# Will this change to a Trainium2 kernel pass its check?

The kernel runs 3 model parts in a row (vith, minicpm2, bitnet) on the 8 cores of one Trainium2 chip. It is written with Tile and Bass and kept as a source tree under src/, which a build step joins into one file. The check builds it, runs it in the instruction-level simulator with the race detector on, and compares the outputs with a reference. The source before the change passes.

## The change

~~~diff
--- a/src/bitnet/plan.py
+++ b/src/bitnet/plan.py
@@ -9,11 +9,11 @@
 ENTRIES = [
     ("b_kraw", (128, PAIRS, DIM), BF16, "v_qkv", "v_mlp"),
     ("b_kt", (128, PAIRS, PAST), BF16, "v_attn", "b_attn"),
-    ("b_v", (128, PAIRS, DIM), BF16, "m_c", "b_attn"),
-    ("b_wqkv", (128, TILES, QKV), BF16, "m_c", "b_attn"),
-    ("b_wo", (128, TILES, OUT_COLS), BF16, "b_attn", "b_attn"),
-    ("b_wgate", (128, TILES, HIDDEN), BF16, "b_mlp", "tail"),
-    ("b_wup", (128, TILES, HIDDEN), BF16, "b_mlp", "tail"),
+    ("b_v", (128, PAIRS, DIM), BF16, "m_ab", "b_attn"),
+    ("b_wqkv", (128, TILES, QKV), BF16, "m_ab", "b_attn"),
+    ("b_wo", (128, TILES, OUT_COLS), BF16, "b_attn", "b_oproj"),
+    ("b_wgate", (128, TILES, HIDDEN), BF16, "b_oproj", "tail"),
+    ("b_wup", (128, TILES, HIDDEN), BF16, "b_oproj", "tail"),
     ("b_wdown", (HID, CORES * HID_TILES, OUT_COLS), BF16, "b_mlp", "end"),
     ("b_trig", (128, 2), BF16, "start", "v_qkv"),
     ("b_sgn", (128, 2), F32, "start", "v_qkv"),
@@ -24,9 +24,9 @@
     ("b_ht", (128, TILES, SEQS), BF16, "b_attn", "tail"),
     ("b_xtok", (MINE, WIDTH), BF16, "m_c", "b_attn"),
     ("b_xs", (SEQS, OUT_COLS), BF16, "m_ab", "tail"),
-    ("b_x1s", (SEQS, OUT_COLS), F32, "b_attn", "end"),
+    ("b_x1s", (SEQS, OUT_COLS), F32, "b_oproj", "end"),
     ("b_qkv", (SEQS, QKV), BF16, "b_attn", "b_attn"),
-    ("b_mine", (MINE, CORES * QKV), BF16, "b_attn", "b_mlp"),
+    ("b_mine", (MINE, CORES * QKV), BF16, "m_c", "b_mlp"),
     ("b_t", (128, QKV * CORES // DIM, MINE), BF16, "b_attn", "b_attn"),
     ("b_q", (128, HEADS, MINE), BF16, "b_attn", "b_attn"),
     ("b_k", (128, KV, MINE), F32, "b_attn", "b_attn"),
@@ -37,8 +37,8 @@
     ("b_pt", (128, COLS), BF16, "b_attn", "b_attn"),
     ("b_pn", (1, COLS), BF16, "b_attn", "b_attn"),
     ("b_mnew", (128, COLS), F32, "b_attn", "b_attn"),
-    ("b_mix", (128, HEADS, MINE), BF16, "b_attn", "b_mlp"),
-    ("b_y", (SEQS, OUT_COLS), BF16, "b_attn", "b_attn"),
+    ("b_mix", (128, HEADS, MINE), BF16, "b_attn", "b_oproj"),
+    ("b_y", (SEQS, OUT_COLS), BF16, "b_oproj", "b_oproj"),
     ("b_relu", (SEQS, HIDDEN), F32, "b_mlp", "tail"),
     ("b_hid", (SEQS, HIDDEN), BF16, "b_mlp", "tail"),
     ("b_hidt", (HID, HID_TILES * SEQS), BF16, "b_mlp", "end"),
@@ -55,13 +55,13 @@
 KV_END = Q_COLS + KV_COLS
 KEYS = [Load("b_kraw", _pairs("bitnet_k_past"), "v_qkv", cut=6)]
 LOADS = [
-    Load("b_wqkv", _tiles("bitnet_w_q"), "m_c", _part(0, Q_COLS), cut=5),
-    Load("b_wqkv", _tiles("bitnet_w_k"), "m_c", _part(Q_COLS, KV_END)),
-    Load("b_wqkv", _tiles("bitnet_w_v"), "m_c", _part(KV_END, QKV)),
-    Load("b_v", _pairs("bitnet_v_past"), "m_c", cut=6),
+    Load("b_wqkv", _tiles("bitnet_w_q"), "m_ab", _part(0, Q_COLS), cut=5),
+    Load("b_wqkv", _tiles("bitnet_w_k"), "m_ab", _part(Q_COLS, KV_END)),
+    Load("b_wqkv", _tiles("bitnet_w_v"), "m_ab", _part(KV_END, QKV)),
+    Load("b_v", _pairs("bitnet_v_past"), "m_ab", cut=6),
     Load("b_wo", _tiles("bitnet_w_o"), "b_attn", cut=5),
-    Load("b_wgate", _tiles("bitnet_w_gate"), "b_mlp", cut=5),
-    Load("b_wup", _tiles("bitnet_w_up"), "b_mlp", cut=5),
+    Load("b_wgate", _tiles("bitnet_w_gate"), "b_oproj", cut=5),
+    Load("b_wup", _tiles("bitnet_w_up"), "b_oproj", cut=5),
     Load("b_wdown", _tiles("bitnet_w_down", HID), "b_mlp", cut=8),
 ]
 
--- a/src/common/matmul.py
+++ b/src/common/matmul.py
@@ -22,10 +22,12 @@
         yield
     while filled:
         evacuate()
-def warm(k, bank, count):
-    for _ in range(count):
-        mm = k.nc.tensor.matmul(k.bank(bank, 128, 512), lhsT=k.sb["ident"][:], rhs=k.sb["filler"][:], start=True, stop=True)
-    k.pe.mark(mm)
-    k.finish(pe=[bank, "ident", "filler"])
-    yield
+def warm(k, bank, steps, count):
+    for step in range(steps):
+        for _ in range(count):
+            mm = k.nc.tensor.matmul(k.bank(bank, 128, 512), lhsT=k.sb["ident"][:], rhs=k.sb["filler"][:], start=True, stop=True)
+        k.pe.mark(mm)
+        if step == steps - 1:
+            k.finish(pe=[bank, "ident", "filler"])
+        yield
 
--- a/src/common/vectors.py
+++ b/src/common/vectors.py
@@ -15,12 +15,17 @@
             return slice(at, at + rows)
         at += rows
     raise KeyError(name)
-def load(k, engine):
-    rows = k.sb["vec_rows"]
-    k.nc.vector.memset(rows[:], 0.0)
-    for name, n, width in ROWS:
-        c = column(name)
-        engine.dma_start(rows[c.start : c.stop, 0:width], k.ins[name][:].rearrange("(r w) -> r w", w=width))
+def load(k):
+    rows, act, landed = k.sb["vec_rows"], k.nc.scalar, k.tc.alloc_semaphore("vectors")
+    done = {(landed, 16 * len(ROWS)): [rows[:]]}
+    with k.tc.tile_critical(name="vectors_load", done=done):
+        for name, n, width in ROWS:
+            c = column(name)
+            act.dma_start(rows[c.start : c.stop, 0:width], k.ins[name][:].rearrange("(r w) -> r w", w=width)).then_inc(landed, 16)
+def clear(k):
+    k.dve.mark(k.nc.vector.memset(k.sb["vec_rows"][:], 0.0))
+    k.finish(dve=["vec_rows"])
+    yield
 def turn(k, bank):
     ps = k.bank16(bank, 128, TOTAL)
     v = k.pe.mark(k.nc.tensor.transpose(ps, k.sb["vec_rows"][0:TOTAL, :], k.sb["ident"][0:TOTAL, 0:TOTAL]))
--- a/src/main.py
+++ b/src/main.py
@@ -7,7 +7,7 @@
 from src.minicpm2 import plan as minicpm2
 from src.schedule import STAGES, run
 from src.vith import plan as vith
-RECEIVERS = ("v_hall", "v_rs", "m_hall", "m_rs", "b_hall", "b_mine", "b_xs", "b_hidall", "b_outall")
+RECEIVERS = ("v_hall", "v_rs", "m_hall", "m_rs", "b_hall", "b_mine", "b_xs", "b_hidall", "b_outall", "m_rowsall")
 def input_shard_spec():
     return {**vith.SHARDS, **minicpm2.SHARDS, **bitnet.SHARDS}
 def tile_stack_vith_minicpm2_bitnet_kernel(tc, ins, outs):
--- a/src/minicpm2/attention.py
+++ b/src/minicpm2/attention.py
@@ -33,6 +33,8 @@
             store = sb[f"m_pt{n}"][:, j, 0 : i + 1, at - part.first : at - part.first + rows]
             units.append(attention.Unit(rows, at + rows, _score(k, j, at, rows), TILE_STARTS[0 : i + 1], store))
         mixes[len(units) - 1] = _mix(k, part, j)
+    if 2 in heads:
+        k.dve.mark(k.nc.vector.memset(sb[f"m_mix2{n}"][64:128, :], 0.0))
     yield from attention.run(k, units, sb["m_p"], sb["m_stat"], mixes, by_act=lambda u: u % 3 != 2)
     banks, names = attention.banks(units), [f"m_pt{n}", "m_p", "m_stat"]
     k.finish(
--- a/src/minicpm2/config.py
+++ b/src/minicpm2/config.py
@@ -4,7 +4,8 @@
 TILE_OF = [*range(10), 0, 1]
 HEADS = 3
 DIM = 64
-HID = 120
+HIDDEN = 480
+HID_STARTS = (0, 128, 256, 352)
 HID_TILES = 4
 SCALE = 0.125
 DAMP = 0.194
--- a/src/minicpm2/mlp.py
+++ b/src/minicpm2/mlp.py
@@ -2,7 +2,7 @@
 from src.common.hw import ALU, FN, LN_EXP
 from src.common.matmul import pipeline
 from src.common.section import wait
-from src.minicpm2.config import HID, HID_TILES, TILES
+from src.minicpm2.config import HID_STARTS, HID_TILES, TILES
 BANKS = (0, 1)
 def gate_up(k, part, lo=0, hi=HID_TILES, every=None, lag=0):
     nc, sb, n = k.nc, k.sb, part.name
@@ -10,7 +10,7 @@
     each = min(hi - lo, 512 // part.count // 2 * 2)
     jobs = [(m, w) for m in range(lo, hi, each) for w in ("m_wgate", "m_wup")]
     groups = [
-        (HID, part.count, [[(sb[w][:, t, i * HID : (i + 1) * HID], h[:, :, t, :]) for t in range(TILES)] for i in range(m, m + each)])
+        (128, part.count, [[(sb[w][:, t, at : at + 128], h[:, :, t, :]) for t in range(TILES)] for at in HID_STARTS[m : m + each]])
         for m, w in jobs
     ]
     size, gated, multiplied = each * part.count, {}, {}
@@ -33,6 +33,11 @@
         return k.dve, multiplied[m]
     yield from pipeline(k, groups, BANKS, take, every, lag)
     k.finish(pe=[*BANKS, "m_wgate", "m_wup", f"m_hall{n}"], act=[*BANKS, "m_gate"], dve=[*BANKS, "m_gate", f"m_hid{n}"])
+def clear(k):
+    k.dve.mark(k.nc.vector.memset(k.sb["m_wdown"][0:32, HID_TILES - 1, :], 0.0))
+    k.dve.mark(k.nc.vector.memset(k.sb["m_wo2"][64:128, :], 0.0))
+    k.finish(dve=["m_wdown", "m_wo2"])
+    yield
 def down(k, part, lo=0, hi=TILES):
     sb, n = k.sb, part.name
     yield from partial.project(
--- a/src/minicpm2/output.py
+++ b/src/minicpm2/output.py
@@ -9,6 +9,10 @@
     yield from rows.turn(k, _rows(k, part), k.sb[f"m_y{part.name}"][:], banks)
 def store(k, part):
     exchange.rows_everywhere(k, k.dram["m_out"][:, :], _rows(k, part), (part,))
-def to_dram(k):
-    k.nc.sync.dma_start(k.outs[1][:, :], k.dram["m_out"][:, :])
+def to_dram(k, *parts):
+    rows = slice(parts[0].first, parts[-1].end)
+    k.nc.sync.dma_start(k.outs[1][rows, :], k.dram["m_out"][rows, :])
+def store_last(k, part):
+    exchange.gather(k, k.sb["m_rowsall"][:], _rows(k, part))
+    k.nc.sync.dma_start(k.outs[1][part.cols, :].rearrange("(r n) f -> n r f", n=part.width), k.sb["m_rowsall"][:])
 
--- a/src/minicpm2/plan.py
+++ b/src/minicpm2/plan.py
@@ -1,7 +1,7 @@
 from src.common.hw import BF16, CORES, F32, MESH, TOKENS
 from src.common.parts import THIRDS
 from src.common.stream import Load
-from src.minicpm2.config import DIM, HEADS, HID, HID_TILES, PART_TILES, TILES, WIDTH
+from src.minicpm2.config import DIM, HEADS, HIDDEN, HID_TILES, PART_TILES, TILES, WIDTH
 SHARDS = {
     **{f"minicpm2_w_{n}": (None, MESH) for n in ("q", "k", "v", "gate", "up")},
     **{f"minicpm2_w_{n}": (MESH, None) for n in ("o", "down")},
@@ -9,11 +9,11 @@
 PARTS = (HEADS + 2) * DIM
 ENTRIES = [
     ("m_wqkv", (128, TILES, PARTS), BF16, "v_qkv", "m_c"),
-    ("m_wo01", (128, WIDTH), BF16, "v_attn", "b_attn"),
-    ("m_wo2", (64, WIDTH), BF16, "v_attn", "b_attn"),
-    ("m_wgate", (128, TILES, HID * HID_TILES), BF16, "v_attn", "b_mlp"),
-    ("m_wup", (128, TILES, HID * HID_TILES), BF16, "v_attn", "b_mlp"),
-    ("m_wdown", (HID, HID_TILES, WIDTH), BF16, "v_attn", "b_mlp"),
+    ("m_wo01", (128, WIDTH), BF16, "v_attn", "b_oproj"),
+    ("m_wo2", (128, WIDTH), BF16, "v_attn", "b_oproj"),
+    ("m_wgate", (128, TILES, HIDDEN), BF16, "v_attn", "b_mlp"),
+    ("m_wup", (128, TILES, HIDDEN), BF16, "v_attn", "b_mlp"),
+    ("m_wdown", (128, HID_TILES, WIDTH), BF16, "v_attn", "tail"),
     ("m_turn", (128, 128), BF16, "start", "m_c"),
     ("m_scale", (128, 2), F32, "start", "m_c"),
     ("m_trig", (128, 2, 4, 128), BF16, "start", "v_qkv"),
@@ -29,10 +29,11 @@
     ("m_v", (128, 5, DIM), BF16, "m_ab", "b_attn"),
     ("m_p", (128, 3, TOKENS), BF16, "v_qkv", "b_attn"),
     ("m_stat", (128, 6, 4), F32, "m_ab", "b_attn"),
+    ("m_rowsall", (32, CORES, WIDTH), BF16, "tail", "end"),
     ("m_rowsa", (12, WIDTH), BF16, "m_c", "end"),
     ("rows0", (32, WIDTH), BF16, "v_mlp", "end"),
     ("rows1", (32, WIDTH), BF16, "v_mlp", "end"),
-    ("m_gate", (HID, 512), F32, "m_ab", "b_mlp"),
+    ("m_gate", (128, 512), F32, "m_ab", "b_mlp"),
 ]
 _LIVES = {"a": ("m_ab", "m_ab"), "b": ("m_ab", "b_mlp"), "c": ("b_attn", "tail")}
 for _p in THIRDS:
@@ -41,14 +42,14 @@
     _start = "b_attn" if _n == "c" else "m_ab"
     ENTRIES += [
         (f"m_x{_n}", (128, TILES, _w), F32, "m_ab", "m_c" if _n == "a" else "tail"),
-        (f"m_h{_n}", (128, TILES, _w), BF16, "m_ab", _mlp),
+        (f"m_h{_n}", (128, TILES, _w), BF16, "m_ab" if _n == "c" else "v_mlp", _mlp),
         (f"m_hall{_n}", (128, CORES, TILES * _w), BF16, "v_mlp", _mlp),
         (f"m_pt{_n}", (128, HEADS, max(PART_TILES[_n]) + 1, _p.count), BF16, _start, _attn),
-        (f"m_mix01{_n}", (128, _p.count), BF16, _start, _attn),
-        (f"m_mix2{_n}", (DIM, _p.count), BF16, _start, _attn),
-        (f"m_part{_n}", (128, CORES, TILES * _w), BF16, _start, _mlp if _n != "a" else "m_c"),
-        (f"m_rs{_n}", (128, CORES, TILES * _w), BF16, "m_c" if _n == "c" else "v_mlp", _mlp if _n != "a" else "m_c"),
-        (f"m_hid{_n}", (HID, HID_TILES, _p.count), BF16, {"a": "m_ab", "b": "b_attn", "c": "b_mlp"}[_n], _mlp),
+        (f"m_mix01{_n}", (128, _p.count), BF16, _start, "b_oproj" if _n == "c" else _attn),
+        (f"m_mix2{_n}", (128, _p.count), BF16, _start, "b_oproj" if _n == "c" else _attn),
+        (f"m_part{_n}", (128, CORES, TILES * _w), BF16, "b_oproj" if _n == "c" else _start, _mlp if _n != "a" else "m_c"),
+        (f"m_rs{_n}", (128, CORES, TILES * _w), BF16, "b_attn" if _n == "c" else "v_mlp", _mlp if _n != "a" else "m_c"),
+        (f"m_hid{_n}", (128, HID_TILES, _p.count), BF16, {"a": "m_ab", "b": "b_attn", "c": "b_mlp"}[_n], _mlp),
         (f"m_y{_n}", (128, TILES, _w), BF16, {"a": "m_c", "b": "b_mlp", "c": "tail"}[_n], "end"),
     ]
 def _tiles(name, p=128, cols=slice(None)):
@@ -61,9 +62,10 @@
     Load("m_wqkv", _tiles("minicpm2_w_q", cols=slice(128, 192)), "v_qkv", _part(192, 256)),
     Load("m_wqkv", _tiles("minicpm2_w_v"), "v_qkv", _part(256, 320)),
     Load("m_wo01", lambda k: k.ins["minicpm2_w_o"][0:128, :], "v_attn"),
-    Load("m_wo2", lambda k: k.ins["minicpm2_w_o"][128:192, :], "v_attn"),
+    Load("m_wo2", lambda k: k.ins["minicpm2_w_o"][128:192, :], "v_attn", lambda t: t[0:64, :]),
     Load("m_wgate", _tiles("minicpm2_w_gate"), "v_attn", cut=4),
     Load("m_wup", _tiles("minicpm2_w_up"), "v_attn", cut=4),
-    Load("m_wdown", _tiles("minicpm2_w_down", HID), "v_attn", cut=4),
+    Load("m_wdown", lambda k: k.ins["minicpm2_w_down"][0:384, :].rearrange("(t p) m -> p t m", p=128), "v_attn", lambda t: t[:, 0:3, :], cut=3),
+    Load("m_wdown", lambda k: k.ins["minicpm2_w_down"][384:480, :], "v_attn", lambda t: t[32:128, 3, :]),
 ]
 
--- a/src/schedule.py
+++ b/src/schedule.py
@@ -1,26 +1,29 @@
 from src.bitnet import cache as b_cache, down as b_down, mix as b_mix, mlp as b_mlp, norms as b_norms, oproj as b_oproj, qkv as b_qkv, rope as b_rope, scores as b_scores, tables as b_tables
 from src.common import consts, vectors
+from src.common.matmul import warm
 from src.common.parts import A, B, C, V0, V1
 from src.common.section import weave
 from src.minicpm2 import attention as m_attention, mlp as m_mlp, norms as m_norms, oproj as m_oproj, output as m_output, qkv as m_qkv, tables as m_tables
 from src.vith import attention as v_attention, embed, mlp as v_mlp, norms as v_norms, oproj as v_oproj, output as v_output, qkv as v_qkv
-STAGES = ["start", "v_qkv", "v_attn", "v_mlp", "m_ab", "m_c", "b_attn", "b_mlp", "tail", "end"]
+STAGES = ["start", "v_qkv", "v_attn", "v_mlp", "m_ab", "m_c", "b_attn", "b_oproj", "b_mlp", "tail", "end"]
 def _start(k, stream):
     embed.load(k)
     embed.load_vectors(k)
+    weave(k, "vectors_clear", vectors.clear(k))
+    vectors.load(k)
     consts.build(k)
     stream.now(3)
     weave(k, "embed", embed.turn(k))
     for half in (V0, V1):
         weave(k, f"v_first{half.name}", v_norms.first(k, half))
         v_norms.share(k, half)
-    vectors.load(k, k.nc.sync)
     m_tables.load(k, k.nc.sync)
     b_tables.load(k, k.nc.sync)
     m_tables.build(k)
     weave(k, "vectors", vectors.turn(k, 3))
     for half in (V0, V1):
         weave(k, f"v_bias{half.name}", v_norms.add_bias(k, half, "vith_b_o"))
+    weave(k, "warm_start", warm(k, 3, 1, 8))
 def _vith(k, stream):
     k.stage = "v_qkv"
     weave(k, "v_qkv0", v_qkv.run(k, V0), (stream.beside(6), 0, 1))
@@ -28,20 +31,20 @@
     weave(k, "m_tables", m_tables.turn(k))
     weave(k, "b_tables", b_tables.build(k))
     k.stage = "v_attn"
-    weave(k, "v_attn0", v_attention.run(k, V0), (stream.beside(6), 0, 1))
+    weave(k, "v_attn0", v_attention.run(k, V0), (stream.beside(6), 0, 1), (warm(k, 0, 6, 3), 0, 1))
     weave(k, "v_oproj0", v_oproj.run(k, V0))
     v_oproj.share(k, V0)
-    weave(k, "v_attn1", v_attention.run(k, V1), (stream.beside(2), 0, 1))
+    weave(k, "v_attn1", v_attention.run(k, V1), (stream.beside(2), 0, 1), (warm(k, 0, 6, 3), 0, 1))
     weave(k, "v_norm0", v_norms.second(k, V0), (v_oproj.run(k, V1), 0, 1))
     v_norms.share(k, V0)
     v_oproj.share(k, V1)
-    weave(k, "b_keys", b_cache.turns(k, [(lo, min(60, lo + 8), 3 + i % 5, i % 2 == 0) for i, lo in enumerate(range(0, 60, 8))]))
+    weave(k, "b_keys", b_cache.turns(k, [(lo, min(60, lo + 8), 3 + i % 5, i % 2 == 0) for i, lo in enumerate(range(0, 60, 8))]), (m_mlp.clear(k), 4, 1))
     k.stage = "v_mlp"
-    weave(k, "v_up0", v_norms.second(k, V1), (v_mlp.up(k, V0, banks=(0, 1, 3, 4), lag=3), 0, 1), (stream.beside(5), 0, 1))
+    weave(k, "v_up0", v_norms.second(k, V1), (v_mlp.up(k, V0, banks=(0, 1, 3, 4), lag=3), 0, 1), (stream.beside(6), 0, 1))
     v_norms.share(k, V1)
     weave(k, "v_down0", v_mlp.down(k, V0), (stream.beside(3), 0, 1))
     v_oproj.share(k, V0)
-    weave(k, "v_up1", v_mlp.up(k, V1), (stream.beside(5), 0, 1))
+    weave(k, "v_up1", v_mlp.up(k, V1), (stream.beside(4), 0, 1))
     weave(k, "v_down1", v_mlp.down(k, V1), (_v0_to_m(k), 0, 1), (stream.beside(2), 0, 1))
     m_norms.share(k, A)
     m_norms.share(k, B)
@@ -55,77 +58,75 @@
     yield from m_norms.first(k, C, k.dve.count)
 def _minicpm2(k, stream):
     k.stage = "m_ab"
-    weave(k, "m_qkva", m_qkv.run(k, A), (m_norms.keep_input(k, A), 0, 1))
-    weave(k, "m_attna", m_attention.run(k, A), (m_qkv.run(k, B), 0, 1))
+    weave(k, "m_qkva", warm(k, 3, 1, 8), (m_qkv.run(k, A), 0, 1), (m_norms.keep_input(k, A), 0, 1))
+    weave(k, "m_attna", m_attention.run(k, A), (m_qkv.run(k, B), 0, 1), (stream.beside(5), 0, 1))
     weave(k, "m_oproja", m_oproj.run(k, A))
     m_oproj.share(k, A)
-    weave(k, "m_firstc", _v1_to_m(k))
+    weave(k, "m_firstc", _v1_to_m(k), (stream.beside(2), 0, 1))
     m_norms.share(k, C)
     weave(k, "m_norm2a", m_norms.second(k, A), (m_norms.keep_input(k, B), 2, 1))
     m_norms.share(k, A)
-    weave(k, "m_attnb0", m_attention.run(k, B, (0,)), (m_norms.keep_input(k, C), 0, 1))
-    weave(k, "m_gatea", m_mlp.gate_up(k, A, every=12, lag=1), (m_attention.run(k, B, (1,)), 0, 1))
+    weave(k, "m_attnb0", m_attention.run(k, B, (0,)), (m_norms.keep_input(k, C), 0, 1), (warm(k, 0, 4, 3), 0, 1))
+    weave(k, "m_gatea", m_mlp.gate_up(k, A, every=12, lag=1), (m_attention.run(k, B, (1,)), 0, 1), (stream.beside(6), 0, 1))
     weave(k, "m_downa", m_mlp.down(k, A), (m_attention.run(k, B, (2,)), 0, 1))
     m_oproj.share(k, A)
-    weave(k, "m_oprojb", m_oproj.run(k, B))
+    weave(k, "m_oprojb", m_oproj.run(k, B), (v_output.turn(k, V0, (6, 7)), 0, 1))
     m_oproj.share(k, B)
+    v_output.store(k, V0)
     k.stage = "m_c"
     weave(k, "b_first", _a_to_bitnet(k))
     b_norms.share(k)
-    weave(k, "m_qkvc", m_qkv.run(k, C), (stream.beside(7), 0, 1), (m_output.turn(k, A, (6, 7)), 1, 1))
-    weave(k, "b_keep", b_norms.keep_input(k))
+    weave(k, "m_qkvc", m_qkv.run(k, C), (m_output.turn(k, A, (6, 7)), 1, 1))
 def _a_to_bitnet(k):
     yield from m_output.finish(k, A)
     yield from b_norms.first(k, k.dve.count)
 def _bitnet(k, stream):
     k.stage = "b_attn"
-    weave(k, "b_qkv", b_qkv.run(k), (m_attention.run(k, C, (0,)), 0, 1), (stream.beside(6), 0, 1))
+    weave(k, "b_qkv", b_qkv.run(k))
     b_qkv.share(k)
+    weave(k, "m_attnc0", m_attention.run(k, C, (0,)), (v_output.turn(k, V1, (0, 1)), 1, 1), (b_norms.keep_input(k), 2, 1), (stream.beside(5), 0, 1))
+    b_norms.slices(k)
     m_output.store(k, A)
-    b_norms.slices(k)
     weave(k, "m_norm2b", m_norms.second(k, B))
     m_norms.share(k, B)
+    v_output.store(k, V1)
+    v_output.to_dram(k)
     weave(k, "b_rope", b_rope.run(k), (m_attention.run(k, C, (1,)), 0, 1))
-    weave(k, "b_scores", b_scores.run(k), (m_attention.run(k, C, (2,)), 0, 1), (stream.beside(3), 0, 1))
-    weave(k, "b_mix", b_mix.run(k), (stream.beside(2), 0, 1))
+    weave(k, "b_scores", b_scores.run(k), (m_attention.run(k, C, (2,)), 0, 1))
+    weave(k, "b_mix", b_mix.run(k))
     b_mix.share(k)
-    weave(k, "m_oprojc", m_oproj.run(k, C))
+    k.stage = "b_oproj"
+    weave(k, "m_oprojc", m_oproj.run(k, C), (stream.beside(5), 0, 1))
     m_oproj.share(k, C)
-    weave(k, "m_gateb0", m_mlp.gate_up(k, B, 0, 2, every=12))
+    weave(k, "m_gateb0", m_mlp.gate_up(k, B, 0, 2, every=12), (stream.beside(3), 0, 1))
     weave(k, "b_oproj", b_oproj.run(k))
     b_oproj.share(k)
-    weave(k, "m_gateb1", m_mlp.gate_up(k, B, 2, 4, every=12))
+    weave(k, "m_gateb1", m_mlp.gate_up(k, B, 2, 4, every=12), (stream.beside(2), 0, 1))
     weave(k, "m_norm2c", m_norms.second(k, C))
     m_norms.share(k, C)
     k.stage = "b_mlp"
-    weave(k, "b_norm2", b_norms.second(k), (m_mlp.down(k, B), 0, 1), (stream.beside(4), 0, 1))
+    weave(k, "b_norm2", b_norms.second(k), (m_mlp.down(k, B), 0, 1))
     b_norms.share(k)
     m_oproj.share(k, B)
-    weave(k, "m_gatec0", m_mlp.gate_up(k, C, 0, 2, every=12), (stream.beside(6), 0, 1))
-    weave(k, "b_gate", b_mlp.gate(k), (m_output.finish(k, B), 0, 1), (stream.beside(4), 0, 1))
-    weave(k, "b_up", b_mlp.up(k))
+    weave(k, "m_gatec0", m_mlp.gate_up(k, C, 0, 2, every=12), (stream.beside(4), 0, 1))
+    weave(k, "b_gate", b_mlp.gate(k), (m_output.finish(k, B), 0, 1))
+    weave(k, "b_up", b_mlp.up(k), (m_output.turn(k, B, (0, 1)), 0, 1))
     b_mlp.share(k)
-    weave(k, "m_gatec1", m_mlp.gate_up(k, C, 2, 4, every=12), (m_output.turn(k, B, (6, 7)), 0, 1), (stream.beside(4), 0, 1))
     m_output.store(k, B)
+    m_output.to_dram(k, A, B)
+    weave(k, "m_gatec1", m_mlp.gate_up(k, C, 2, 4, every=12), (stream.beside(4), 0, 1))
+    k.stage = "tail"
     weave(k, "b_down", b_down.run(k))
     b_down.store(k)
     weave(k, "m_downc", m_mlp.down(k, C))
     m_oproj.share(k, C)
-    k.stage = "tail"
     weave(k, "m_finc", m_output.finish(k, C))
     weave(k, "m_rowsc", m_output.turn(k, C, (6, 7)))
-    m_output.store(k, C)
-    m_output.to_dram(k)
-def _y0(k):
-    for half in (V0, V1):
-        weave(k, f"v_rows{half.name}", v_output.turn(k, half, (6, 7)))
-        v_output.store(k, half)
-    v_output.to_dram(k)
+    m_output.store_last(k, C)
 def run(k, stream):
     k.stage = "start"
     _start(k, stream)
     _vith(k, stream)
     _minicpm2(k, stream)
-    _y0(k)
     _bitnet(k, stream)
 
--- a/src/vith/plan.py
+++ b/src/vith/plan.py
@@ -38,7 +38,7 @@
         (f"v_part{_n}", (128, CORES, TILES * _w), BF16, "v_attn", "v_mlp" if _p is V0 else "m_ab"),
         (f"v_rs{_n}", (128, CORES, TILES * _w), BF16, "start", "v_mlp" if _p is V0 else "m_ab"),
         (f"v_hid{_n}", (128, HID_TILES, _p.count), BF16, "v_mlp", "v_mlp"),
-        (f"v_y{_n}", (128, TILES, _w), BF16, "v_mlp", "m_ab"),
+        (f"v_y{_n}", (128, TILES, _w), BF16, "v_mlp", "m_ab" if _p is V0 else "b_attn"),
     ]
 def _rows(name, p=128):
     return lambda k: k.ins[name][:, :].rearrange("(t p) m -> p t m", p=p)
~~~

## Review

The diff adds store_last in src/minicpm2/output.py, a new tile m_rowsall and a moved v_output.turn. Starting from the names rows0, rows1, m_rowsa and the rows helpers in the diff: which lines of src/ hold or use these row tiles, and who turns, stores and sends them?

~~~text
$ grep -rnE 'rows0|rows1|m_rows|_rows\(|rows\.turn|rows_everywhere|def gather|to_dram|def everywhere|v_out|m_out"' src
src/main.py:17:    k.dram = {"v_out": nc.dram_tensor("v_out", [512, 1280], BF16), "m_out": nc.dram_tensor("m_out", [512, 1536], BF16)}
src/minicpm2/output.py:3:def _rows(k, part):
src/minicpm2/output.py:4:    return k.sb[{"a": "m_rowsa", "b": "rows0", "c": "rows1"}[part.name]][0 : part.width, :]
src/minicpm2/output.py:9:    yield from rows.turn(k, _rows(k, part), k.sb[f"m_y{part.name}"][:], banks)
src/minicpm2/output.py:11:    exchange.rows_everywhere(k, k.dram["m_out"][:, :], _rows(k, part), (part,))
src/minicpm2/output.py:12:def to_dram(k):
src/minicpm2/output.py:13:    k.nc.sync.dma_start(k.outs[1][:, :], k.dram["m_out"][:, :])
src/minicpm2/plan.py:32:    ("m_rowsa", (12, WIDTH), BF16, "m_c", "end"),
src/minicpm2/plan.py:33:    ("rows0", (32, WIDTH), BF16, "v_mlp", "end"),
src/minicpm2/plan.py:34:    ("rows1", (32, WIDTH), BF16, "v_mlp", "end"),
src/schedule.py:6:from src.vith import attention as v_attention, embed, mlp as v_mlp, norms as v_norms, oproj as v_oproj, output as v_output, qkv as v_qkv
src/schedule.py:50:    yield from v_output.finish(k, V0)
src/schedule.py:54:    yield from v_output.finish(k, V1)
src/schedule.py:116:    weave(k, "m_rowsc", m_output.turn(k, C, (6, 7)))
src/schedule.py:118:    m_output.to_dram(k)
src/schedule.py:121:        weave(k, f"v_rows{half.name}", v_output.turn(k, half, (6, 7)))
src/schedule.py:122:        v_output.store(k, half)
src/schedule.py:123:    v_output.to_dram(k)
src/common/exchange.py:14:def gather(k, out, mine):
src/common/exchange.py:18:def rows_everywhere(k, out, rows, parts):
src/vith/output.py:4:def _rows(k, part):
src/vith/output.py:10:    yield from rows.turn(k, _rows(k, part), k.sb[f"v_y{part.name}"][:], banks)
src/vith/output.py:12:    exchange.rows_everywhere(k, k.dram["v_out"][:, :], _rows(k, part), (A, B) if part is V0 else (C,))
src/vith/output.py:13:def to_dram(k):
src/vith/output.py:14:    k.nc.sync.dma_start(k.outs[0][:, :], k.dram["v_out"][:, :])
src/vith/plan.py:43:def _rows(name, p=128):
src/vith/plan.py:51:    Load("v_wo", _rows("vith_w_o", DIM), "start"),
src/vith/plan.py:52:    Load("v_wup", _rows("vith_w_up"), "start", cut=5),
src/vith/plan.py:53:    Load("v_wdown", _rows("vith_w_down"), "start", cut=5),
src/bitnet/norms.py:17:    k.act.mark(act.copy(sb["b_xtok"][:, 0:1536], sb["m_rowsa"][:]))
src/bitnet/norms.py:18:    k.act.mark(act.copy(sb["b_xtok"][:, 1536:], sb["m_rowsa"][:, 0:1024]))
src/bitnet/norms.py:19:    k.finish(act=["b_x", "m_ya", "b_xtok", "m_rowsa"])
~~~

The rows tiles are m_rowsa, rows0 and rows1; bitnet/norms.py:17-19 reads m_rowsa, and rows_everywhere and gather live in src/common/exchange.py. Following the diff's calls of exchange: what exactly does src/common/exchange.py do line by line, and what waits does it hold?

~~~text
$ grep -rnE . src/common/exchange.py
1:from contextlib import contextmanager
2:from src.common.hw import CORES, GROUP
3:SEMS = 48
4:@contextmanager
5:def opened(k, receivers):
6:    outs = [(k.sb[r] if isinstance(r, str) else r)[:] for r in receivers]
7:    with k.tc.collective(replica_groups=GROUP, shared_outs=outs, sems=SEMS) as k.cc:
8:        k.slots = iter(k.cc.sems)
9:        yield
10:def _move(k, out, calls, how):
11:    got = next(k.slots)
12:    n = sum(k.cc.remote_dma_broadcast_einops(dst, src, remote_sem=got, **{how: pattern}) for dst, src, pattern in calls)
13:    k.cc.wait_inc(got, n, acquire=[out])
14:def gather(k, out, mine):
15:    _move(k, out, [(out, mine, "R p f -> S p R f")], "repeat")
16:def swap(k, out, parts):
17:    _move(k, out, [(out, parts, "R p S f -> S p R f")], "rearrange")
18:def rows_everywhere(k, out, rows, parts):
19:    calls, at = [], 0
20:    for part in parts:
21:        calls.append((out[part.cols, :], rows[at : at + part.width, :], "R p f -> S (R p) f"))
22:        at += part.width
23:    _move(k, out, calls, "repeat")
24:def sequences_to_owner(k, mine, qkv, q_cols):
25:    q_end = CORES * q_cols
26:    q = mine[:, 0:q_end].rearrange("a (r f) -> a r f", r=CORES)
27:    kv = mine[:, q_end:].rearrange("a (c r f) -> a c r f", c=2, r=CORES)
28:    _move(k, mine, [
29:        (q, qkv[:, 0:q_cols], "R (S a) f -> S a R f"),
30:        (kv, qkv[:, q_cols:].rearrange("n (c f) -> n c f", c=2), "R (S a) c f -> S a c R f"),
31:    ], "rearrange")
32:def rows_to_owner(k, mine, cols):
33:    _move(k, mine, [(mine.rearrange("a (r f) -> a r f", r=CORES), cols, "R (S a) f -> S a R f")], "rearrange")
34:def columns_to_owner(k, mine, rows):
35:    _move(k, mine, [(mine, rows, "R a (S f) -> S (R a) f")], "rearrange")
~~~

From the names weave and wait in the diff: which lines of src/common/section.py define them, and what does each mark count?

~~~text
$ grep -rnE '^' src/common/section.py
1:from contextlib import contextmanager
2:SETS = 3
3:class Line:
4:    def __init__(self, tc, name):
5:        self.sem, self.count = tc.alloc_semaphore(name), 0
6:    def mark(self, inst):
7:        inst.then_inc(self.sem, 1)
8:        self.count += 1
9:        return self.count
10:def wait(engine, line, count):
11:    if count:
12:        engine.wait_ge(line.sem, count)
13:class Lines:
14:    def __init__(self, tc):
15:        self.sets = [{n: Line(tc, f"{n}{i}") for n in ("pe", "act", "dve", "pool")} for i in range(SETS)]
16:        self.turn = 0
17:    def next(self):
18:        self.turn += 1
19:        lines = self.sets[self.turn % SETS]
20:        for line in lines.values():
21:            line.count = 0
22:        return lines
23:@contextmanager
24:def section(k, name):
25:    lines = k.lines.next()
26:    k.pe, k.act, k.dve, k.pool = (lines[n] for n in ("pe", "act", "dve", "pool"))
27:    k.done = {}
28:    with k.tc.tile_critical(name=name, done=k.done):
29:        yield
30:        for line in lines.values():
31:            if line.count:
32:                k.done.setdefault((line.sem, line.count), [])
33:def weave(k, name, main, *others):
34:    with section(k, name):
35:        for i, _ in enumerate(main):
36:            for stage, first, every in others:
37:                if i >= first and (i - first) % every == 0:
38:                    next(stage, None)
39:        for stage, _, _ in others:
40:            for _ in stage:
(41 lines in all)
~~~

Section.py:33-41 starts each side generator at its own step and drains it afterwards, and exchange.py:10-13 names the output of a move in acquire= and does not name the sender's rows there. The diff moves many stream.beside counts and cuts: how does src/common/stream.py count its pieces, and does it stop early or late?

~~~text
$ grep -rnE '^' src/common/stream.py
1:from src.common.section import section
2:RING = 4
3:class Load:
4:    def __init__(self, name, src, stage, view=lambda t: t[:], cut=1):
5:        self.name, self.src, self.stage, self.view, self.cut = name, src, stage, view, cut
6:    def pieces(self):
7:        return [(self, i) for i in range(self.cut)]
8:    def operands(self, k, i):
9:        dst, src = self.view(k.sb[self.name]), self.src(k)
10:        if self.cut == 1:
11:            return dst, src
12:        n = dst.shape[1]
13:        lo, hi = i * n // self.cut, (i + 1) * n // self.cut
14:        return dst[:, lo:hi], src[:, lo:hi]
15:class Stream:
16:    def __init__(self, k, loads, stages):
17:        self.k, self.stages = k, stages
18:        self.queue = [piece for load in loads for piece in load.pieces()]
19:        self.issued, self.counts = 0, {}
20:        self.ring = [k.tc.alloc_semaphore(f"load{i}") for i in range(RING)]
21:    def _issue(self):
22:        k, (load, i) = self.k, self.queue.pop(0)
23:        assert self.stages.index(load.stage) <= self.stages.index(k.stage), f"{load.name} is not due in {k.stage}"
24:        if self.counts.get("section") is not k.done:
25:            self.counts = {"section": k.done}
26:        slot = self.issued % RING
27:        sem, before = self.ring[slot], self.counts.get(slot, 0)
28:        if before:
29:            k.nc.sync.wait_ge(sem, before)
30:        dst, src = load.operands(k, i)
31:        k.nc.sync.dma_start(dst, src).then_inc(sem, 16)
32:        self.counts[slot] = before + 16
33:        k.done.setdefault((sem, before + 16), []).append(k.sb[load.name][:])
34:        self.issued += 1
35:    def now(self, count):
36:        for _ in range(count):
37:            with section(self.k, f"load_{self.issued}"):
38:                self._issue()
39:    def beside(self, count):
40:        k = self.k
(45 lines in all)
~~~

Stream.py:18-33 shows each cut is one piece, taken in queue order; line 23 asserts that a piece's stage has come, so an early piece would be refused, while a late one passes this line. From the Load lines of the diff: what is the whole queue order and how many pieces does each stage take?

~~~text
$ grep -rnE 'Load\(|Stream\(|LOADS|KEYS|stream\.(now|beside)|opened\(|sequences_to|columns_to|rows_to_owner|Part\(' src
src/main.py:19:    with tc.manual_schedule(), exchange.opened(k, [*receivers, *k.dram.values()]):
src/main.py:20:        run(k, Stream(k, vith.LOADS + bitnet.KEYS + minicpm2.LOADS + bitnet.LOADS, STAGES))
src/minicpm2/plan.py:58:LOADS = [
src/minicpm2/plan.py:59:    Load("m_wqkv", _tiles("minicpm2_w_q", cols=slice(0, 128)), "v_qkv", _part(0, 128)),
src/minicpm2/plan.py:60:    Load("m_wqkv", _tiles("minicpm2_w_k"), "v_qkv", _part(128, 192)),
src/minicpm2/plan.py:61:    Load("m_wqkv", _tiles("minicpm2_w_q", cols=slice(128, 192)), "v_qkv", _part(192, 256)),
src/minicpm2/plan.py:62:    Load("m_wqkv", _tiles("minicpm2_w_v"), "v_qkv", _part(256, 320)),
src/minicpm2/plan.py:63:    Load("m_wo01", lambda k: k.ins["minicpm2_w_o"][0:128, :], "v_attn"),
src/minicpm2/plan.py:64:    Load("m_wo2", lambda k: k.ins["minicpm2_w_o"][128:192, :], "v_attn"),
src/minicpm2/plan.py:65:    Load("m_wgate", _tiles("minicpm2_w_gate"), "v_attn", cut=4),
src/minicpm2/plan.py:66:    Load("m_wup", _tiles("minicpm2_w_up"), "v_attn", cut=4),
src/minicpm2/plan.py:67:    Load("m_wdown", _tiles("minicpm2_w_down", HID), "v_attn", cut=4),
src/schedule.py:12:    stream.now(3)
src/schedule.py:26:    weave(k, "v_qkv0", v_qkv.run(k, V0), (stream.beside(6), 0, 1))
src/schedule.py:27:    weave(k, "v_qkv1", v_qkv.run(k, V1), (stream.beside(6), 0, 1))
src/schedule.py:31:    weave(k, "v_attn0", v_attention.run(k, V0), (stream.beside(6), 0, 1))
src/schedule.py:34:    weave(k, "v_attn1", v_attention.run(k, V1), (stream.beside(2), 0, 1))
src/schedule.py:40:    weave(k, "v_up0", v_norms.second(k, V1), (v_mlp.up(k, V0, banks=(0, 1, 3, 4), lag=3), 0, 1), (stream.beside(5), 0, 1))
src/schedule.py:42:    weave(k, "v_down0", v_mlp.down(k, V0), (stream.beside(3), 0, 1))
src/schedule.py:44:    weave(k, "v_up1", v_mlp.up(k, V1), (stream.beside(5), 0, 1))
src/schedule.py:45:    weave(k, "v_down1", v_mlp.down(k, V1), (_v0_to_m(k), 0, 1), (stream.beside(2), 0, 1))
src/schedule.py:75:    weave(k, "m_qkvc", m_qkv.run(k, C), (stream.beside(7), 0, 1), (m_output.turn(k, A, (6, 7)), 1, 1))
src/schedule.py:82:    weave(k, "b_qkv", b_qkv.run(k), (m_attention.run(k, C, (0,)), 0, 1), (stream.beside(6), 0, 1))
src/schedule.py:89:    weave(k, "b_scores", b_scores.run(k), (m_attention.run(k, C, (2,)), 0, 1), (stream.beside(3), 0, 1))
src/schedule.py:90:    weave(k, "b_mix", b_mix.run(k), (stream.beside(2), 0, 1))
src/schedule.py:101:    weave(k, "b_norm2", b_norms.second(k), (m_mlp.down(k, B), 0, 1), (stream.beside(4), 0, 1))
src/schedule.py:104:    weave(k, "m_gatec0", m_mlp.gate_up(k, C, 0, 2, every=12), (stream.beside(6), 0, 1))
src/schedule.py:105:    weave(k, "b_gate", b_mlp.gate(k), (m_output.finish(k, B), 0, 1), (stream.beside(4), 0, 1))
src/schedule.py:108:    weave(k, "m_gatec1", m_mlp.gate_up(k, C, 2, 4, every=12), (m_output.turn(k, B, (6, 7)), 0, 1), (stream.beside(4), 0, 1))
src/common/parts.py:10:V0 = Part("0", 0, 32, 0)
src/common/parts.py:11:V1 = Part("1", 32, 32, 256)
src/common/parts.py:13:A = Part("a", 0, 12, 0)
src/common/parts.py:14:B = Part("b", 12, 20, 96)
src/common/parts.py:15:C = Part("c", 32, 32, 256)
src/common/exchange.py:5:def opened(k, receivers):
src/common/exchange.py:24:def sequences_to_owner(k, mine, qkv, q_cols):
src/common/exchange.py:32:def rows_to_owner(k, mine, cols):
src/common/exchange.py:34:def columns_to_owner(k, mine, rows):
src/vith/plan.py:47:LOADS = [
src/vith/plan.py:48:    Load("v_wv", _perm("vith_w_v"), "start"),
(58 lines in all)
~~~

The new counts 5+2, 6, 5, 5, 3+2 and 4+4 take the 7, 6, 5, 5, 5 and 8 bitnet pieces in due stages, and both versions issue the same number before m_ab (6+3+4+2 against 5+3+5+2). The diff weaves the bitnet keep_input into the section m_attnc0, beside attention: which tiles and banks does src/bitnet/norms.py touch there?

~~~text
$ cat -n src/bitnet/norms.py | sed -n '1,50p'
1	from src.bitnet.config import MINE, TILE_OF, TILES, WIDTH
2	from src.common import exchange, norm
3	from src.common.hw import ALU
4	from src.common.section import wait
5	from src.common.vectors import column
6	BANK = 2
7	def share(k):
8	    exchange.gather(k, k.sb["b_hall"][:], k.sb["b_h"][:].rearrange("p t n -> p (t n)"))
9	def first(k, x_at=0):
10	    squared = yield from norm.squares(k, "b", k.sb["m_ya"][:], k.sb["vec"][:, column("bitnet_g_a")], TILE_OF, x_at)
11	    yield from norm.scale(k, "b", k.sb["b_h"][:], TILE_OF, squared)
12	def keep_input(k):
13	    sb, act = k.sb, k.nc.scalar
14	    k.act.mark(act.copy(sb["b_x"][:, 0:12, :], sb["m_ya"][:]))
15	    k.act.mark(act.copy(sb["b_x"][:, 12:20, :], sb["m_ya"][:, 0:8, :]))
16	    yield
17	    k.act.mark(act.copy(sb["b_xtok"][:, 0:1536], sb["m_rowsa"][:]))
18	    k.act.mark(act.copy(sb["b_xtok"][:, 1536:], sb["m_rowsa"][:, 0:1024]))
19	    k.finish(act=["b_x", "m_ya", "b_xtok", "m_rowsa"])
20	    yield
21	def slices(k):
22	    exchange.columns_to_owner(k, k.sb["b_xs"][:], k.sb["b_xtok"][:])
23	def second(k):
24	    nc, sb = k.nc, k.sb
25	    ps = k.bank16(BANK, 128, TILES * MINE)
26	    for t in range(TILES):
27	        tr = nc.tensor.transpose(ps[:, t * MINE : (t + 1) * MINE], sb["b_mine"][:, t * 128 : (t + 1) * 128], sb["ident"][0:MINE, 0:MINE])
28	    wait(nc.vector, k.pe, k.pe.mark(tr))
29	    v = k.dve.mark(nc.vector.tensor_tensor(sb["b_x"][:], sb["b_x"][:], ps.rearrange("p (t n) -> p t n", n=MINE), op=ALU.add))
30	    k.finish(pe=[BANK, "b_mine", "ident"], dve=[BANK, "b_x"])
31	    squared = yield from norm.squares(k, "b", sb["b_x"][:], sb["vec"][:, column("bitnet_g_m")], range(TILES), v)
32	    yield from norm.scale(k, "b", sb["b_h"][:], range(TILES), squared)
~~~

keep_input (norms.py:12-19) reads m_ya and m_rowsa on ACT and writes b_x and b_xtok; it marks no bank, so moving it needs those tiles alive in b_attn. RECEIVERS also names b_hidall and b_outall, which peers write while a core may still lag: what lives do b_x, b_hidall, b_outall and the rest have in src/bitnet/plan.py?

~~~text
$ cat -n src/bitnet/plan.py | sed -n '1,54p'
1	from src.bitnet.config import COLS, DIM, HALF, HEADS, HID, HIDDEN, HID_TILES, KV, KV_COLS, MINE, OUT_COLS, PAIRS, PAST, Q_COLS, QKV, SEQS, TILES, WIDTH
2	from src.common.hw import BF16, CORES, F32, MESH
3	from src.common.stream import Load
4	SHARDS = {
5	    **{f"bitnet_w_{n}": (None, MESH) for n in ("q", "k", "v", "o", "gate", "up", "down")},
6	    "bitnet_k_past": (MESH, None, None, None),
7	    "bitnet_v_past": (MESH, None, None, None),
8	}
9	ENTRIES = [
10	    ("b_kraw", (128, PAIRS, DIM), BF16, "v_qkv", "v_mlp"),
11	    ("b_kt", (128, PAIRS, PAST), BF16, "v_attn", "b_attn"),
12	    ("b_v", (128, PAIRS, DIM), BF16, "m_c", "b_attn"),
13	    ("b_wqkv", (128, TILES, QKV), BF16, "m_c", "b_attn"),
14	    ("b_wo", (128, TILES, OUT_COLS), BF16, "b_attn", "b_attn"),
15	    ("b_wgate", (128, TILES, HIDDEN), BF16, "b_mlp", "tail"),
16	    ("b_wup", (128, TILES, HIDDEN), BF16, "b_mlp", "tail"),
17	    ("b_wdown", (HID, CORES * HID_TILES, OUT_COLS), BF16, "b_mlp", "end"),
18	    ("b_trig", (128, 2), BF16, "start", "v_qkv"),
19	    ("b_sgn", (128, 2), F32, "start", "v_qkv"),
20	    ("b_rot", (128, 128), BF16, "start", "b_attn"),
21	    ("b_x", (128, TILES, MINE), F32, "m_c", "tail"),
22	    ("b_h", (128, TILES, MINE), BF16, "m_c", "tail"),
23	    ("b_hall", (128, CORES, TILES * MINE), BF16, "m_ab", "tail"),
24	    ("b_ht", (128, TILES, SEQS), BF16, "b_attn", "tail"),
25	    ("b_xtok", (MINE, WIDTH), BF16, "m_c", "b_attn"),
26	    ("b_xs", (SEQS, OUT_COLS), BF16, "m_ab", "tail"),
27	    ("b_x1s", (SEQS, OUT_COLS), F32, "b_attn", "end"),
28	    ("b_qkv", (SEQS, QKV), BF16, "b_attn", "b_attn"),
29	    ("b_mine", (MINE, CORES * QKV), BF16, "b_attn", "b_mlp"),
30	    ("b_t", (128, QKV * CORES // DIM, MINE), BF16, "b_attn", "b_attn"),
31	    ("b_q", (128, HEADS, MINE), BF16, "b_attn", "b_attn"),
32	    ("b_k", (128, KV, MINE), F32, "b_attn", "b_attn"),
33	    ("b_prod", (128, COLS), F32, "b_attn", "b_attn"),
34	    ("b_st", (128, COLS), F32, "b_attn", "b_attn"),
35	    ("b_p", (HALF, 2, PAST + 2), BF16, "b_attn", "b_attn"),
36	    ("b_stat", (HALF, 8), F32, "b_attn", "b_attn"),
37	    ("b_pt", (128, COLS), BF16, "b_attn", "b_attn"),
38	    ("b_pn", (1, COLS), BF16, "b_attn", "b_attn"),
39	    ("b_mnew", (128, COLS), F32, "b_attn", "b_attn"),
40	    ("b_mix", (128, HEADS, MINE), BF16, "b_attn", "b_mlp"),
41	    ("b_y", (SEQS, OUT_COLS), BF16, "b_attn", "b_attn"),
42	    ("b_relu", (SEQS, HIDDEN), F32, "b_mlp", "tail"),
43	    ("b_hid", (SEQS, HIDDEN), BF16, "b_mlp", "tail"),
44	    ("b_hidt", (HID, HID_TILES * SEQS), BF16, "b_mlp", "end"),
45	    ("b_hidall", (HID, CORES, HID_TILES * SEQS), BF16, "b_mlp", "end"),
46	    ("b_out", (SEQS, OUT_COLS), BF16, "b_mlp", "end"),
47	    ("b_outall", (SEQS, CORES, OUT_COLS), BF16, "b_mlp", "end"),
48	]
49	def _tiles(name, p=128):
50	    return lambda k: k.ins[name][:, :].rearrange("(t p) m -> p t m", p=p)
51	def _part(lo, hi):
52	    return lambda t: t[:, :, lo:hi]
53	def _pairs(name):
54	    return lambda k: k.ins[name][:, :, :, :].rearrange("b h s e -> s (b h) e")
~~~

b_x lives m_c to tail, b_hidall and b_outall b_mlp to end, so the moved keep_input and b_down keep live tiles. Next hazard, from the diff's warm banks 0 and 3 and its new turn banks (6, 7) and (0, 1): which PSUM banks do the woven partners use, and do any clash?

~~~text
$ grep -rnE 'BANKS? ?=|BANKS\b.*\(|[a-z]*banks?=|def banks|SCORE|MIX_|bank\([0-9a-z]|bank16\([0-9A-Za-z]|return .*range\(' src
src/minicpm2/tables.py:24:        ps = k.bank16(c, 128, 512)
src/minicpm2/mlp.py:6:BANKS = (0, 1)
src/minicpm2/plan.py:55:    return lambda k: k.ins[name][:, cols].rearrange("(t p) m -> p t m", p=p)
src/minicpm2/attention.py:19:        ps = k.bank(bank, DIM, part.count, row0=row)
src/minicpm2/qkv.py:7:    ps = k.bank(bank, rows, part.count)
src/minicpm2/qkv.py:20:    ps = k.bank(bank, 128, n)
src/minicpm2/qkv.py:31:    ps = k.bank16(bank, rows, len(tiles) * DIM)
src/minicpm2/qkv.py:55:    ps = k.bank(1, 128, part.count)
src/minicpm2/oproj.py:3:BANKS = (0, 1)
src/schedule.py:40:    weave(k, "v_up0", v_norms.second(k, V1), (v_mlp.up(k, V0, banks=(0, 1, 3, 4), lag=3), 0, 1), (stream.beside(5), 0, 1))
src/common/norm.py:3:BANK = 2
src/common/norm.py:16:    return buffer[:, 0 : tiles * n].rearrange("p (t n) -> p t n", n=n)
src/common/partial.py:13:        return line, line.mark(copy(dst, ps.rearrange("p (t r n) -> p r t n", t=len(cuts[g]), n=w)))
src/common/stream.py:7:        return [(self, i) for i in range(self.cut)]
src/common/rows.py:6:        ps = k.bank16(b, n, w * 128)
src/common/vectors.py:25:    ps = k.bank16(bank, 128, TOTAL)
src/common/attention.py:3:S_BANKS, T_BANKS = (3, 4, 5), (6, 7)
src/common/attention.py:5:def banks(units):
src/common/attention.py:6:    return (*S_BANKS[: len(units)], *T_BANKS[: len(units)])
src/common/attention.py:40:        ps = k.bank16(T_BANKS[u % 2], 128, len(unit.starts) * unit.rows)
src/common/attention.py:46:        src = k.bank16(T_BANKS[u % 2], 128, len(unit.starts) * unit.rows).rearrange("p (c n) -> p c n", n=unit.rows)
src/common/matmul.py:12:        ps = k.bank(bank, rows, cols * len(products))
src/common/matmul.py:27:        mm = k.nc.tensor.matmul(k.bank(bank, 128, 512), lhsT=k.sb["ident"][:], rhs=k.sb["filler"][:], start=True, stop=True)
src/common/residual.py:7:    ps = k.bank(bank, 128, size)
src/common/kernel.py:9:    def bank(self, i, rows, cols, row0=0, col0=0):
src/common/kernel.py:11:    def bank16(self, i, rows, cols, row0=0, col0=0):
src/vith/mlp.py:7:BANKS = (0, 1)
src/vith/mlp.py:8:def up(k, part, lo=0, hi=HID_TILES, banks=BANKS, lag=0):
src/vith/plan.py:44:    return lambda k: k.ins[name][:, :].rearrange("(t p) m -> p t m", p=p)
src/vith/plan.py:46:    return lambda k: k.ins[name][:, :].rearrange("(p t) m -> p t m", t=TILES)
src/vith/attention.py:12:            ps = k.bank(bank, DIM, part.count)
src/vith/embed.py:15:    ps = k.bank16(bank, 128, TILES * OWN)
src/vith/embed.py:19:    return ps.rearrange("p (t n) -> p t n", n=OWN), v
src/vith/qkv.py:22:    turned = k.bank16(2, 128, 2 * HEADS * DIM)
src/vith/oproj.py:3:BANKS = (0, 1)
src/bitnet/down.py:5:BANK = 7
src/bitnet/mix.py:6:MIX_BANK, NEW_BANK = 7, 5
src/bitnet/mix.py:16:    out = k.bank(MIX_BANK, 128, COLS)
src/bitnet/mix.py:21:    k.finish(pe=[MIX_BANK, NEW_BANK, "b_v", "b_pt", "b_pn", "ones"], dve=[MIX_BANK, NEW_BANK, "b_mnew", "b_t", "b_mix"])
src/bitnet/mlp.py:6:GATE_BANK, UP_BANK, TURN_BANK = 4, 5, 6
(56 lines in all)
~~~

The banks of m_oprojb (0, 1) and of b_up (5, 6) stay apart from the turns woven beside them, (6, 7) and (0, 1), but the bank of m_attention.py:19 and vith/attention.py:12 is not shown yet. From the diff's longer ENTRIES lives: which code in src/ places them, and what limit does it set?

~~~text
$ grep -rnE 'ENTRIES|[Ll]ayout|place|offset|limit|lives|alloc|def (finish|bank|bank16)|self\.done|done\.setdefault|in receivers|RECEIVERS|sorted|raise|SBUF|\b(1[89][0-9]|2[0-2][0-9]) \* 1024' src
src/main.py:10:RECEIVERS = ("v_hall", "v_rs", "m_hall", "m_rs", "b_hall", "b_mine", "b_xs", "b_hidall", "b_outall")
src/main.py:15:    arena = Arena(nc, consts.ENTRIES + vectors.ENTRIES + norm.ENTRIES + vith.ENTRIES + minicpm2.ENTRIES + bitnet.ENTRIES, STAGES)
src/main.py:18:    receivers = [name for name in arena.sb if name.startswith(RECEIVERS)]
src/minicpm2/output.py:5:def finish(k, part):
src/minicpm2/plan.py:10:ENTRIES = [
src/minicpm2/plan.py:42:    ENTRIES += [
src/common/norm.py:6:ENTRIES = [
src/common/section.py:5:        self.sem, self.count = tc.alloc_semaphore(name), 0
src/common/section.py:32:                k.done.setdefault((line.sem, line.count), [])
src/common/arena.py:10:def lay(entries, stages, base, limit):
src/common/arena.py:16:    queue = sorted(spans, key=lambda n: (-(spans[n][2] - spans[n][1]) * spans[n][0], spans[n][3]))
src/common/arena.py:18:        placed, out = [], {}
src/common/arena.py:22:            for lo, hi in sorted((lo, hi) for lo, hi, c, d in placed if not (d < a or b < c)):
src/common/arena.py:26:            if at + size > limit:
src/common/arena.py:28:            placed.append((at, at + size, a, b))
src/common/arena.py:31:            return out, max(hi for _, hi, _, _ in placed)
src/common/arena.py:34:    raise AssertionError(f"{name}: no room for {size} bytes")
src/common/arena.py:39:        print(f"SBUF plan: {top - base} bytes from {base} of {nc.sbuf_usable_end}")
src/common/arena.py:40:        self.slab = nc.alloc_sbuf_tensor("arena", [128, (top - nc.sbuf_base) // 2], BF16)
src/common/arena.py:41:        self.sb = {e[0]: nc.alloc_sbuf_tensor_at(e[0], list(e[1]), e[2], offset=at[e[0]]) for e in entries}
src/common/arena.py:43:        self.banks = [nc.alloc_psum_tensor(f"bank{i}", [128, 512], F32) for i in range(8)]
src/common/stream.py:20:        self.ring = [k.tc.alloc_semaphore(f"load{i}") for i in range(RING)]
src/common/stream.py:33:        k.done.setdefault((sem, before + 16), []).append(k.sb[load.name][:])
src/common/consts.py:4:ENTRIES = [
src/common/vectors.py:10:ENTRIES = [("vec_rows", (128, 128), BF16, "start", "start"), ("vec", (128, TOTAL), F32, "start", "end")]
src/common/vectors.py:17:    raise KeyError(name)
src/common/attention.py:5:def banks(units):
src/common/exchange.py:6:    outs = [(k.sb[r] if isinstance(r, str) else r)[:] for r in receivers]
src/common/kernel.py:9:    def bank(self, i, rows, cols, row0=0, col0=0):
src/common/kernel.py:11:    def bank16(self, i, rows, cols, row0=0, col0=0):
src/common/kernel.py:14:    def finish(self, **used):
src/common/kernel.py:18:            listed = self.done.setdefault((line.sem, line.count), [])
src/vith/output.py:6:def finish(k, part):
src/vith/plan.py:11:ENTRIES = [
src/vith/plan.py:31:    ENTRIES += [
src/build.py:3:The modules import each other as usual, by full path: "from src.common.arena import place", "from src.common import arena".
src/build.py:20:    return SRC.parent / (module.replace(".", "/") + ".py")
src/build.py:47:        self.prefix = "" if name == "src.main" else name.removeprefix("src.").replace(".", "_") + "__"
src/build.py:89:            self.edits.append((n.lineno, n.col_offset, n.end_col_offset, new))
src/build.py:95:                self.edit(n.lineno, n.col_offset, n.id, new)
(57 lines in all)
~~~

Arena.py:10-34 places entries by inclusive stage spans and raises when it finds no room, so the new lives keep overlaps apart; whether room suffices is not shown. Still open from the diff's hunk in m_attention: which rows does the mix take, and does finish cover m_mix2?

~~~text
$ cat -n src/minicpm2/attention.py | sed -n '1,50p'
1	from src.common import attention
2	from src.common.section import wait
3	from src.minicpm2.config import DIM, HEADS, PART_TILES, TILE_SIZES, TILE_STARTS
4	def _operands(sb, j):
5	    if j == 0:
6	        return sb["m_q01"][0:64, :], sb["m_kq"][0:64, :]
7	    return (sb["m_q01"] if j == 1 else sb["m_kq"])[64:128, :], sb["m_k2"][64:128, :]
8	def _score(k, j, at, rows):
9	    sb, pe, end = k.sb, k.nc.tensor, at + rows
10	    q, key = _operands(sb, j)
11	    def go(ps):
12	        pe.matmul(ps, lhsT=q[:, at:end], rhs=key[:, 0:end], start=True, stop=False)
13	        return pe.matmul(ps[:, at:end], lhsT=sb["ident"][0:rows, 0:rows], rhs=sb["causal"][0:rows, 0:rows], start=False, stop=True)
14	    return go
15	def _mix(k, part, j):
16	    sb, nc, n = k.sb, k.nc, part.name
17	    row = 64 if j == 1 else 0
18	    def go(bank):
19	        ps = k.bank(bank, DIM, part.count, row0=row)
20	        last = PART_TILES[n][-1]
21	        for c in range(last + 1):
22	            rows, lo = TILE_SIZES[c], max(0, TILE_STARTS[c] - part.first)
23	            mm = nc.tensor.matmul(ps[:, lo:], lhsT=sb["m_v"][0:rows, c, :], rhs=sb[f"m_pt{n}"][0:rows, j, c, lo:], start=c == 0, stop=c == last)
24	        wait(nc.vector, k.pe, k.pe.mark(mm))
25	        return k.dve, k.dve.mark(nc.vector.tensor_copy(sb[f"m_mix{2 if j == 2 else '01'}{n}"][row : row + DIM, :], ps))
26	    return go
27	def run(k, part, heads=range(HEADS)):
28	    sb, n = k.sb, part.name
29	    units, mixes = [], {}
30	    for j in heads:
31	        for i in PART_TILES[n]:
32	            at, rows = TILE_STARTS[i], TILE_SIZES[i]
33	            store = sb[f"m_pt{n}"][:, j, 0 : i + 1, at - part.first : at - part.first + rows]
34	            units.append(attention.Unit(rows, at + rows, _score(k, j, at, rows), TILE_STARTS[0 : i + 1], store))
35	        mixes[len(units) - 1] = _mix(k, part, j)
36	    yield from attention.run(k, units, sb["m_p"], sb["m_stat"], mixes, by_act=lambda u: u % 3 != 2)
37	    banks, names = attention.banks(units), [f"m_pt{n}", "m_p", "m_stat"]
38	    k.finish(
39	        pe=[*banks, *names, *(["m_q01"] if set(heads) - {2} else []), *(["m_kq"] if set(heads) - {1} else []), *(["m_k2"] if set(heads) - {0} else []), "m_v", "ident", "causal"],
40	        act=[*banks, *names],
41	        dve=[*banks, *names, *[f"m_mix{m}{n}" for m in ("01", "2") if set(heads) & ({0, 1} if m == "01" else {2})]],
42	    )
43	    yield
~~~

m_attention.py:17-42 puts the mix in row 0 or 64, marks m_mix2 on DVE, and finish lists attention banks from 3 on. From the diff's changed warm signature, removed HID, widened m_mix2 and m_wo2: which other callers, imports and operands use them?

~~~text
$ grep -rnE 'warm\(|import.*warm|filler|minicpm2.config import|m_wo|"m_wdown|m_mix|sb\[f?"m_hid|sb\["m_gate|mixes\[|mixes:|for bank|_BANKS\[|keep_input|bank, DIM|tensor_copy\(sb\[f"v_mix|ROWS|vectors\.load' src
src/minicpm2/output.py:2:from src.minicpm2.config import DAMP
src/minicpm2/tables.py:4:from src.minicpm2.config import SCALE
src/minicpm2/mlp.py:5:from src.minicpm2.config import HID, HID_TILES, TILES
src/minicpm2/mlp.py:19:        gate = sb["m_gate"][:, 0:size]
src/minicpm2/mlp.py:31:        out = sb[f"m_hid{n}"][:, m : m + each, :].rearrange("p t n -> p (t n)")
src/minicpm2/mlp.py:40:        lambda s, m: sb["m_wdown"][:, s, m * 128 : (m + 1) * 128], lambda s: sb[f"m_hid{n}"][:, s, :],
src/minicpm2/mlp.py:41:        HID_TILES, BANKS, ["m_wdown", f"m_hid{n}"],
src/minicpm2/plan.py:4:from src.minicpm2.config import DIM, HEADS, HID, HID_TILES, PART_TILES, TILES, WIDTH
src/minicpm2/plan.py:12:    ("m_wo01", (128, WIDTH), BF16, "v_attn", "b_attn"),
src/minicpm2/plan.py:13:    ("m_wo2", (64, WIDTH), BF16, "v_attn", "b_attn"),
src/minicpm2/plan.py:16:    ("m_wdown", (HID, HID_TILES, WIDTH), BF16, "v_attn", "b_mlp"),
src/minicpm2/plan.py:47:        (f"m_mix01{_n}", (128, _p.count), BF16, _start, _attn),
src/minicpm2/plan.py:48:        (f"m_mix2{_n}", (DIM, _p.count), BF16, _start, _attn),
src/minicpm2/plan.py:63:    Load("m_wo01", lambda k: k.ins["minicpm2_w_o"][0:128, :], "v_attn"),
src/minicpm2/plan.py:64:    Load("m_wo2", lambda k: k.ins["minicpm2_w_o"][128:192, :], "v_attn"),
src/minicpm2/plan.py:67:    Load("m_wdown", _tiles("minicpm2_w_down", HID), "v_attn", cut=4),
src/minicpm2/attention.py:3:from src.minicpm2.config import DIM, HEADS, PART_TILES, TILE_SIZES, TILE_STARTS
src/minicpm2/attention.py:19:        ps = k.bank(bank, DIM, part.count, row0=row)
src/minicpm2/attention.py:25:        return k.dve, k.dve.mark(nc.vector.tensor_copy(sb[f"m_mix{2 if j == 2 else '01'}{n}"][row : row + DIM, :], ps))
src/minicpm2/attention.py:35:        mixes[len(units) - 1] = _mix(k, part, j)
src/minicpm2/attention.py:41:        dve=[*banks, *names, *[f"m_mix{m}{n}" for m in ("01", "2") if set(heads) & ({0, 1} if m == "01" else {2})]],
src/minicpm2/qkv.py:3:from src.minicpm2.config import DIM, PART_TILES, TILES, TILE_SIZES, TILE_STARTS
src/minicpm2/norms.py:4:from src.minicpm2.config import DAMP, TILE_OF
src/minicpm2/norms.py:14:def keep_input(k, part):
src/minicpm2/oproj.py:2:from src.minicpm2.config import TILES
src/minicpm2/oproj.py:6:    w, mix = (sb["m_wo01"], sb["m_wo2"]), (sb[f"m_mix01{n}"], sb[f"m_mix2{n}"])
src/minicpm2/oproj.py:10:        2, BANKS, ["m_wo01", "m_wo2", f"m_mix01{n}", f"m_mix2{n}"],
src/schedule.py:17:    vectors.load(k, k.nc.sync)
src/schedule.py:58:    weave(k, "m_qkva", m_qkv.run(k, A), (m_norms.keep_input(k, A), 0, 1))
src/schedule.py:64:    weave(k, "m_norm2a", m_norms.second(k, A), (m_norms.keep_input(k, B), 2, 1))
src/schedule.py:66:    weave(k, "m_attnb0", m_attention.run(k, B, (0,)), (m_norms.keep_input(k, C), 0, 1))
src/schedule.py:76:    weave(k, "b_keep", b_norms.keep_input(k))
src/common/consts.py:10:    ("filler", (128, 512), BF16, "start", "end"),
src/common/consts.py:20:    g.memset(sb["filler"][:], 0.0)
src/common/vectors.py:3:ROWS = [
src/common/vectors.py:9:TOTAL = sum(r for _, r, _ in ROWS)
src/common/vectors.py:13:    for n, rows, _ in ROWS:
src/common/vectors.py:21:    for name, n, width in ROWS:
src/common/attention.py:6:    return (*S_BANKS[: len(units)], *T_BANKS[: len(units)])
src/common/attention.py:20:        scored[u] = k.pe.mark(unit.score(k.bank(S_BANKS[u % 3], unit.rows, unit.keys)))
(50 lines in all)
~~~

No other line of the printed part calls warm or imports HID beyond mlp.py:5 and plan.py:4, which the diff replaces; the vith mix bank was not shown. From attention.run's mixes, the turn helper and finish: which bank does a mix get, what does a turn wait for, and how are finished tiles listed?

~~~text
$ grep -rnE 'mix|bank = |def turn|transpose\(|k\.finish\(|listed|copy\(|wait\(.*(turned|copied|taken|freed|v|done)' src/common
src/common/norm.py:25:    wait(act, k.act, v)
src/common/norm.py:33:    wait(nc.vector, k.dve, x_at)
src/common/norm.py:34:    wait(nc.vector, k.pe, v)
src/common/norm.py:36:    wait(nc.scalar, k.dve, v)
src/common/norm.py:38:    wait(nc.vector, k.act, v)
src/common/norm.py:40:    k.finish(pe=[BANK, "ones", *k.named(x16)], dve=[BANK, f"nm_xg_{tag}", *k.named(x, gain)], act=[f"nm_sq_{tag}", f"nm_xg_{tag}"])
src/common/norm.py:54:    wait(nc.scalar, k.dve, x_at)
src/common/norm.py:55:    wait(nc.vector, k.dve, x_at)
src/common/norm.py:59:    k.finish(act=[f"nm_sq_{tag}", *k.named(x)], dve=[f"nm_xg_{tag}", *k.named(x, gain)])
src/common/norm.py:70:    wait(nc.vector, k.act, v)
src/common/norm.py:71:    wait(nc.vector, k.dve, k.dve.count)
src/common/norm.py:76:        wait(nc.vector, k.dve, v)
src/common/norm.py:78:    k.finish(pe=[BANK, "ones", f"nm_sq_{tag}"], act=[BANK, "eps", f"nm_row_{tag}"], dve=[f"nm_row_{tag}", f"nm_xg_{tag}", *k.named(out, *([bias] if bias is not None else []))])
src/common/partial.py:11:        wait(engine, k.pe, v)
src/common/partial.py:13:        return line, line.mark(copy(dst, ps.rearrange("p (t r n) -> p r t n", t=len(cuts[g]), n=w)))
src/common/partial.py:15:    k.finish(pe=[*banks, *reads], dve=[*banks, *k.named(out)], act=[*banks, *k.named(out)])
src/common/rows.py:2:def turn(k, out, y, banks):
src/common/rows.py:8:            tr = nc.tensor.transpose(ps[:, t * 128 : (t + 1) * 128], y[:, lo + t, :], k.sb["ident"][:])
src/common/rows.py:11:        wait(engine, k.pe, v)
src/common/rows.py:12:        line.mark(copy(out[:, lo * 128 : (lo + w) * 128], ps))
src/common/rows.py:13:        k.finish(pe=["ident", b, *k.named(y)], **{name: [b, *k.named(out)]})
src/common/vectors.py:24:def turn(k, bank):
src/common/vectors.py:26:    v = k.pe.mark(k.nc.tensor.transpose(ps, k.sb["vec_rows"][0:TOTAL, :], k.sb["ident"][0:TOTAL, 0:TOTAL]))
src/common/vectors.py:27:    wait(k.nc.vector, k.pe, v)
src/common/vectors.py:28:    k.dve.mark(k.nc.vector.tensor_copy(k.sb["vec"][:], ps))
src/common/vectors.py:29:    k.finish(pe=[bank, "vec_rows", "ident"], dve=[bank, "vec"])
src/common/attention.py:10:def run(k, units, p_ring, stat, mixes, by_act):
src/common/attention.py:24:        wait(dve, k.pe, scored[u])
src/common/attention.py:26:        wait(act, k.dve, peaked[u])
src/common/attention.py:28:            wait(act, k.pe, turned[u - RING])
src/common/attention.py:31:    def turn(u):
src/common/attention.py:34:        wait(dve, k.act, exped[u])
src/common/attention.py:35:        wait(dve, k.dve, k.dve.mark(dve.reciprocal(st[:, 2:3], st[:, 1:2])))
src/common/attention.py:39:        wait(pe, k.dve, normed[u])
src/common/attention.py:42:            tr = pe.transpose(ps[:, c * unit.rows : (c + 1) * unit.rows], p[:, at : at + 128], ident[0 : unit.rows, 0 : unit.rows])
src/common/attention.py:48:        wait(engine, k.pe, turned[u])
src/common/attention.py:49:        stored[u] = free[u % 2] = (line, line.mark(copy(unit.store, src)))
src/common/attention.py:50:    def mix(u):
src/common/attention.py:52:            wait(pe, *stored[v])
src/common/attention.py:53:        free[u % 2] = mixes[u](T_BANKS[u % 2])
(51 lines in all)
~~~

attention.py:53 gives a mix bank 6 or 7, and rows.py:8-13 orders each turn by a PE wait and lists bank, source and output, so warm bank 0 and the turn banks (0, 1) woven beside m_attnc0 stay apart from attention. The room of the arena and keep_input of minicpm2/norms.py:14 were not opened. Does the changed kernel pass with the moved loads, lives and final gather?

## Verdict

1. The change moves loads, turns and stores, pads minicpm2 to 128 rows, adds warm-ups and ends with a gather into m_rowsall.
2. Loads: stream.py:23 refuses early pieces. Counts 5+2, 6, 5, 5, 3+2 and 4+4 match wqkv 5+1+1, v 6, wo 5, gate 5, up 5, wdown 8, each in its stage.
3. Banks: attention uses 3-7 (attention.py:3, 53), minicpm2/oproj.py and vith/oproj.py 0 and 1, bitnet/mlp.py 4-6. Turns on (6, 7) beside m_oprojb and on (0, 1) beside m_attnc0 and b_up do not clash; neither does warm on bank 0.
4. keep_input now follows m_qkvc in another section; norms.py:19 and rows.py:13 list m_rowsa, and b_x, b_xtok live through b_attn. slices and store follow it.
5. Padding: hidden 352-383 comes twice, but rows 0-31 of the last m_wdown tile are zero; m_wo2 and m_mix2 rows 64-127 are zero. DMA and memset rows are disjoint.
6. m_rowsall, weighing most: a peer sends after receiving every core's m_partc, hence after each m_downc; b_mlp tiles are then likely dead. Index 256+32R+p matches the rearrange in store_last, with part C of parts.py:15.
7. vec_rows: the memset closes its section before the ACT loads; the total of 16 per load needs all of them. The library's wait was not read.
8. Open: arena room (arena.py:34) and minicpm2 keep_input's banks beside warm. Both likely hold.

Forecast: passes.

## The check

~~~text
tile_stack_vith_minicpm2_bitnet.py: 50 modules, 1651 lines
Relative error of output 0 in the simulator: 3.357e-03
Relative error of output 1 in the simulator: 3.805e-03
Relative error of output 2 in the simulator: 6.495e-03
1 passed
~~~

## What the pass rests on

The check passed with relative errors 3.357e-03, 3.805e-03 and 6.495e-03. The padded layout loads only rows 32 to 127 of the last m_wdown tile, so m_mlp.clear from the diff is the one writer meant for rows 0 to 31. How do clear and down in the changed src/minicpm2/mlp.py write and read that tile?

~~~text
$ cat -n src/minicpm2/mlp.py | sed -n '1,50p'
1	from src.common import partial
2	from src.common.hw import ALU, FN, LN_EXP
3	from src.common.matmul import pipeline
4	from src.common.section import wait
5	from src.minicpm2.config import HID_STARTS, HID_TILES, TILES
6	BANKS = (0, 1)
7	def gate_up(k, part, lo=0, hi=HID_TILES, every=None, lag=0):
8	    nc, sb, n = k.nc, k.sb, part.name
9	    h = sb[f"m_hall{n}"][:].rearrange("p r (t n) -> p r t n", n=part.width)
10	    each = min(hi - lo, 512 // part.count // 2 * 2)
11	    jobs = [(m, w) for m in range(lo, hi, each) for w in ("m_wgate", "m_wup")]
12	    groups = [
13	        (128, part.count, [[(sb[w][:, t, at : at + 128], h[:, :, t, :]) for t in range(TILES)] for at in HID_STARTS[m : m + each]])
14	        for m, w in jobs
15	    ]
16	    size, gated, multiplied = each * part.count, {}, {}
17	    def take(g, ps, v):
18	        m, w = jobs[g]
19	        gate = sb["m_gate"][:, 0:size]
20	        if w == "m_wgate":
21	            if m == lo:
22	                nc.scalar.preload_act_table_set("silu_and_others")
23	            wait(nc.scalar, k.pe, v)
24	            wait(nc.scalar, k.dve, multiplied.get(m - each, 0))
25	            gated[m] = k.act.mark(nc.scalar.activation(gate, ps, FN.Silu))
26	            if m + each == hi:
27	                nc.scalar.preload_act_table_set(LN_EXP)
28	            return k.act, gated[m]
29	        wait(nc.vector, k.act, gated[m])
30	        wait(nc.vector, k.pe, v)
31	        out = sb[f"m_hid{n}"][:, m : m + each, :].rearrange("p t n -> p (t n)")
32	        multiplied[m] = k.dve.mark(nc.vector.tensor_tensor(out, gate, ps, op=ALU.mult))
33	        return k.dve, multiplied[m]
34	    yield from pipeline(k, groups, BANKS, take, every, lag)
35	    k.finish(pe=[*BANKS, "m_wgate", "m_wup", f"m_hall{n}"], act=[*BANKS, "m_gate"], dve=[*BANKS, "m_gate", f"m_hid{n}"])
36	def clear(k):
37	    k.dve.mark(k.nc.vector.memset(k.sb["m_wdown"][0:32, HID_TILES - 1, :], 0.0))
38	    k.dve.mark(k.nc.vector.memset(k.sb["m_wo2"][64:128, :], 0.0))
39	    k.finish(dve=["m_wdown", "m_wo2"])
40	    yield
41	def down(k, part, lo=0, hi=TILES):
42	    sb, n = k.sb, part.name
43	    yield from partial.project(
44	        k, part, sb[f"m_part{n}"][:], range(lo, hi),
45	        lambda s, m: sb["m_wdown"][:, s, m * 128 : (m + 1) * 128], lambda s: sb[f"m_hid{n}"][:, s, :],
46	        HID_TILES, BANKS, ["m_wdown", f"m_hid{n}"],
47	    )
~~~

The lines of mlp.py printed above hold the writer, clear (36-40), and the reader, down (41-47). From the diff's clear and Load hunks, whether another writer touches the same rows is still open: which lines of the changed src/ name m_wdown, m_wo2 or m_mlp.clear?

~~~text
$ grep -rnE 'm_wdown|m_wo2|m_mlp\.(clear|down)' src
src/minicpm2/mlp.py:37:    k.dve.mark(k.nc.vector.memset(k.sb["m_wdown"][0:32, HID_TILES - 1, :], 0.0))
src/minicpm2/mlp.py:38:    k.dve.mark(k.nc.vector.memset(k.sb["m_wo2"][64:128, :], 0.0))
src/minicpm2/mlp.py:39:    k.finish(dve=["m_wdown", "m_wo2"])
src/minicpm2/mlp.py:45:        lambda s, m: sb["m_wdown"][:, s, m * 128 : (m + 1) * 128], lambda s: sb[f"m_hid{n}"][:, s, :],
src/minicpm2/mlp.py:46:        HID_TILES, BANKS, ["m_wdown", f"m_hid{n}"],
src/minicpm2/plan.py:13:    ("m_wo2", (128, WIDTH), BF16, "v_attn", "b_oproj"),
src/minicpm2/plan.py:16:    ("m_wdown", (128, HID_TILES, WIDTH), BF16, "v_attn", "tail"),
src/minicpm2/plan.py:65:    Load("m_wo2", lambda k: k.ins["minicpm2_w_o"][128:192, :], "v_attn", lambda t: t[0:64, :]),
src/minicpm2/plan.py:68:    Load("m_wdown", lambda k: k.ins["minicpm2_w_down"][0:384, :].rearrange("(t p) m -> p t m", p=128), "v_attn", lambda t: t[:, 0:3, :], cut=3),
src/minicpm2/plan.py:69:    Load("m_wdown", lambda k: k.ins["minicpm2_w_down"][384:480, :], "v_attn", lambda t: t[32:128, 3, :]),
src/minicpm2/oproj.py:6:    w, mix = (sb["m_wo01"], sb["m_wo2"]), (sb[f"m_mix01{n}"], sb[f"m_mix2{n}"])
src/minicpm2/oproj.py:10:        2, BANKS, ["m_wo01", "m_wo2", f"m_mix01{n}", f"m_mix2{n}"],
src/schedule.py:41:    weave(k, "b_keys", b_cache.turns(k, [(lo, min(60, lo + 8), 3 + i % 5, i % 2 == 0) for i, lo in enumerate(range(0, 60, 8))]), (m_mlp.clear(k), 4, 1))
src/schedule.py:71:    weave(k, "m_downa", m_mlp.down(k, A), (m_attention.run(k, B, (2,)), 0, 1))
src/schedule.py:108:    weave(k, "b_norm2", b_norms.second(k), (m_mlp.down(k, B), 0, 1))
src/schedule.py:121:    weave(k, "m_downc", m_mlp.down(k, C))
~~~

The grep over the whole of src/ shows two writers of m_wdown: the loads at plan.py:68-69, which leave rows 0 to 31 of tile 3 alone, and the memset at mlp.py:37. Does the padded layout fail when that one memset and its listing are taken away, and with which message?

The memset at src/minicpm2/mlp.py:37 is the one writer of rows 0 to 31 of the last m_wdown tile; plan.py:68-69 load tiles 0 to 2 and rows 32 to 127 of tile 3. The zeros cancel the second copy of hidden columns 352 to 383, which HID_STARTS computes twice. Without the memset, m_mlp.down multiplies them by bytes that nothing wrote through m_wdown, so the first read, m_downa on PE, should be refused as a bad read of unwritten or foreign SBUF.

~~~diff
--- a/src/minicpm2/mlp.py
+++ b/src/minicpm2/mlp.py
@@ -34,9 +34,8 @@
     yield from pipeline(k, groups, BANKS, take, every, lag)
     k.finish(pe=[*BANKS, "m_wgate", "m_wup", f"m_hall{n}"], act=[*BANKS, "m_gate"], dve=[*BANKS, "m_gate", f"m_hid{n}"])
 def clear(k):
-    k.dve.mark(k.nc.vector.memset(k.sb["m_wdown"][0:32, HID_TILES - 1, :], 0.0))
     k.dve.mark(k.nc.vector.memset(k.sb["m_wo2"][64:128, :], 0.0))
-    k.finish(dve=["m_wdown", "m_wo2"])
+    k.finish(dve=["m_wo2"])
     yield
 def down(k, part, lo=0, hi=TILES):
     sb, n = k.sb, part.name
~~~

Bad read: the kernel should build, then the simulator should stop at a PE matmul of m_downa that reads m_wdown, likely with an uninitialized or potentially conflicting message, before any output is compared.

~~~text
tile_stack_vith_minicpm2_bitnet.py: 50 modules, 1650 lines
E   concourse.bass_interp.WorkerFailure: Worker process crashed during simulation: 1 (exit code 1), 2 (exit code 1), 3 (exit code 1), 4 (exit code 1), 5 (exit code 1), 6 (exit code 1), 7 (exit code 1), 8 (exit code 1)
E   Worker 1 raised RuntimeError: Attempt to read data for sbuf tensor timed_kernel/m_wdown_163 (id: 76) accessed memory that's potentially conflicting with
E     - timed_kernel/v_wv_124 (debug: Some(OpDebugInfo(OpDebugInfoData { op_name: None, tensorizer_id: None, filename: Some("tile_stack_vith_minicpm2_bitnet.py"), lineno: Some(56), bass_funcname: Some("common_arena__Arena.__init__"), kernel_name: Some("test_tile_stack_vith_minicpm2_bitnet:timed_kernel"), 
E    [len(self.mem_ids) = 164]
E   caused by RuntimeError: in instruction I-2296: OpDebugInfo(OpDebugInfoData { op_name: None, tensorizer_id: None, filename: Some("tile_stack_vith_minicpm2_bitnet.py"), lineno: Some(186), bass_funcname: Some("common_matmul__pipeline"), kernel_name: Some("test_tile_stack_vith_minicpm2_bitnet:timed_kernel"), 
E   (The other workers' errors are in this exception's `raised`, and on stderr.)
1 failed
~~~

## Why

In the changed source, src/minicpm2/plan.py:68-69 loads tiles 0 to 2 of m_wdown and rows 32 to 127 of tile 3, and the memset at src/minicpm2/mlp.py:37 zeroes rows 0 to 31 of tile 3. The matmuls of down (mlp.py:45) read all 128 rows. This version passed; with the memset and its listing in finish removed, worker 1 stopped in common_matmul__pipeline, its m_wdown read potentially conflicting with v_wv. That run bears out the missing writer, not the need for zeros as values. The runs do not isolate the moved loads, the lives or the m_rowsall gather.

Here m_wdown held where loads, with a memset for any rows they left out, wrote every row its matmuls read, and failed where rows 0 to 31 of tile 3 had lost their writer.

Read before the verdict: src/bitnet/norms.py:1-50, src/bitnet/plan.py:1-54, src/minicpm2/attention.py:1-50.
